# Will this change to a Trainium2 kernel pass its check?

The kernel runs 3 model parts in a row (gpt2xl, stablelm, starcoder3) on the 8 cores of one Trainium2 chip. It is written with Tile and Bass and kept as a source tree under src/, which a build step joins into one file. The check builds it, runs it in the instruction-level simulator with the race detector on, and compares the outputs with a reference. The source before the change passes.

## The change

~~~diff
--- a/src/schedule.py
+++ b/src/schedule.py
@@ -112,18 +112,17 @@
         s.last(m.act, m.warm, m.minus_half)
         for n in range(4):
             down2.chunk(m, s, 1, n, m.bank[4 + n])
+        warm.keep(m, s, m.bank[3], 12)
         mark = enter3.rows(m, s, m.bank[0:4])
-        m.sp.wait(mark)
         ready = enter3.centre(m, s, mark)
-        warm.keep(m, s, m.bank[7], 10)
-    exchanges.store_y0(m, 1)
+        warm.keep(m, s, m.bank[7], 6)
     return ready
 def starcoder3(m, x):
     ready = stablelm_down(m, x)
     down2.scatter(m, x, 1)
     with section(m, "project3") as s:
         h3 = enter3.turn(m, s, ready, m.bank[0])
-        warm.keep(m, s, m.bank[7], 6)
+        warm.keep(m, s, m.bank[7], 5)
         project3.run(m, s, h3, m.bank[1])
         output3.residual(m, s)
     project3.scatter(m, x)
@@ -132,13 +131,15 @@
             down2.finish(m, s, n, m.bank[2 + n])
         warm.keep(m, s, m.bank[7], 6)
     down2.send(m, x)
-    down2.store(m)
-    with section(m, "attend3") as s:
+    with section(m, "scores3") as s:
         past, new = m.bank[1:3], m.bank[3]
         turned = rotary3.key(m, s)
         views, marks = scores3.past_scores(m, s, rotary3.query(m, s, m.bank[0]), past)
         new_mark = scores3.new_scores(m, s, rotary3.key_columns(m, s, m.bank[4], turned), new)
+        m.sp.wait(new_mark)
         warm.keep(m, s, m.bank[7], 2)
+    exchanges.store_y0(m, 1)
+    with section(m, "values3") as s:
         mark = scores3.minus_max(m, s, views, marks, new_mark, new, past, m.bank[0])
         warm.keep(m, s, m.bank[7], 2)
         marks = scores3.exponentials(m, s, views, mark, new, past)
@@ -147,7 +148,8 @@
         warm.keep(m, s, m.bank[7], 12)
     values3.gather(m, x)
     with section(m, "output3") as s:
-        output3.run(m, s, m.bank[6])
+        m.sp.wait(output3.run(m, s, m.bank[6]))
+    down2.store(m)
     output3.send(m, x)
 def phase(m, sems, outs, *stages):
     with exchange.opened(m, outs, sems) as cc:
--- a/src/starcoder3/output.py
+++ b/src/starcoder3/output.py
@@ -14,6 +14,7 @@
     mark = m.dve.tick(v.tensor_tensor(m.y3, high, m.y3f, ALU.add))
     bank.freed = (mark,)
     s.last(m.dve, m.y3, m.y3f, m.x3b, bank.f32)
+    return marks[0]
 def residual(m, s):
     m.pool.tick(m.nc.gpsimd.tensor_tensor(m.x3b, m.x3own, m.bo3w, ALU.add))
     s.last(m.pool, m.x3b, m.x3own, m.bo3w)
~~~

## Review

Nothing has been printed yet beyond the diff, which moves store_y0 and down2.store, splits attend3 into scores3 and values3, and moves or adds waits on m.sp. Which files does src/ hold?

~~~text
$ wc -l src/*
    1 src/NAME
    1 src/__init__.py
  206 src/build.py
    1 src/common/__init__.py
   36 src/common/arena.py
   42 src/common/consts.py
   32 src/common/exchange.py
   42 src/common/flip.py
   24 src/common/gemm.py
   48 src/common/lines.py
   37 src/common/norm.py
   21 src/common/stream.py
   17 src/common/tables.py
    7 src/common/warm.py
    1 src/gpt2xl/__init__.py
   29 src/gpt2xl/attention.py
   16 src/gpt2xl/config.py
   17 src/gpt2xl/down.py
   20 src/gpt2xl/exchanges.py
   18 src/gpt2xl/finish.py
   52 src/gpt2xl/front.py
   23 src/gpt2xl/loads.py
   17 src/gpt2xl/norm1.py
   24 src/gpt2xl/norm2.py
   25 src/gpt2xl/pads.py
   41 src/gpt2xl/plan.py
   35 src/gpt2xl/project.py
   35 src/gpt2xl/qkv.py
   81 src/gpt2xl/scores.py
   21 src/gpt2xl/up.py
   36 src/gpt2xl/vectors.py
   30 src/main.py
  170 src/schedule.py
    1 src/stablelm/__init__.py
    9 src/stablelm/config.py
   36 src/stablelm/down.py
   39 src/stablelm/enter.py
   27 src/stablelm/hidden.py
   19 src/stablelm/plan.py
    1 src/starcoder3/__init__.py
    7 src/starcoder3/config.py
   19 src/starcoder3/constants.py
   57 src/starcoder3/enter.py
   17 src/starcoder3/keys.py
   22 src/starcoder3/output.py
   51 src/starcoder3/plan.py
   15 src/starcoder3/project.py
   43 src/starcoder3/rotary.py
   65 src/starcoder3/scores.py
   26 src/starcoder3/values.py
 1660 total
~~~

The listing named 50 files, with schedule.py at 170 lines. What do the stages of schedule.py before, inside and after the changed region do, and in which order?

~~~text
$ cat -n src/schedule.py | sed -n '91,170p'
91	    exchanges.send_y0(m, x, 1)
92	    with section(m, "hidden_b") as s:
93	        names = ((m.w3[:, :, 0:384], "w_q"), (m.w3[:, :, 384:416], "w_k"), (m.w3[:, :, 416:448], "w_v"))
94	        weights(m, s, [(t, "starcoder3_" + name) for t, name in names])
95	        wide = lambda name: m.ins["starcoder3_" + name][None, :].partition_broadcast(24)
96	        m.stream.load(s, m.b3w, [(m.b3w[:, a:a + n], wide(name)) for a, name, n in ((0, "b_q", 384), (384, "b_k", 32), (416, "b_v", 32))])
97	        m.stream.load(s, m.bo3w, [(m.bo3w, wide("b_o"))])
98	        for f in range(3, c2.FT):
99	            hidden2.run(m, s, f, m.bank[4 + 2 * (f % 2):6 + 2 * (f % 2)])
100	        down2.pad(m, s)
101	def stablelm_down(m, x):
102	    for n in range(4):
103	        with section(m, f"down2_{n}") as s:
104	            if not n:
105	                weights(m, s, [(m.wo3, "starcoder3_w_o")])
106	            down2.chunk(m, s, 0, n, m.bank[n])
107	        if n % 2:
108	            enter3.gather_parts(m, x, n // 2)
109	    down2.scatter(m, x, 0)
110	    with section(m, "rows3") as s:
111	        m.act.tick(m.nc.scalar.activation(m.warm, m.minus_half, mybir.ActivationFunctionType.Exp))
112	        s.last(m.act, m.warm, m.minus_half)
113	        for n in range(4):
114	            down2.chunk(m, s, 1, n, m.bank[4 + n])
115	        mark = enter3.rows(m, s, m.bank[0:4])
116	        m.sp.wait(mark)
117	        ready = enter3.centre(m, s, mark)
118	        warm.keep(m, s, m.bank[7], 10)
119	    exchanges.store_y0(m, 1)
120	    return ready
121	def starcoder3(m, x):
122	    ready = stablelm_down(m, x)
123	    down2.scatter(m, x, 1)
124	    with section(m, "project3") as s:
125	        h3 = enter3.turn(m, s, ready, m.bank[0])
126	        warm.keep(m, s, m.bank[7], 6)
127	        project3.run(m, s, h3, m.bank[1])
128	        output3.residual(m, s)
129	    project3.scatter(m, x)
130	    with section(m, "finish2") as s:
131	        for n in range(4):
132	            down2.finish(m, s, n, m.bank[2 + n])
133	        warm.keep(m, s, m.bank[7], 6)
134	    down2.send(m, x)
135	    down2.store(m)
136	    with section(m, "attend3") as s:
137	        past, new = m.bank[1:3], m.bank[3]
138	        turned = rotary3.key(m, s)
139	        views, marks = scores3.past_scores(m, s, rotary3.query(m, s, m.bank[0]), past)
140	        new_mark = scores3.new_scores(m, s, rotary3.key_columns(m, s, m.bank[4], turned), new)
141	        warm.keep(m, s, m.bank[7], 2)
142	        mark = scores3.minus_max(m, s, views, marks, new_mark, new, past, m.bank[0])
143	        warm.keep(m, s, m.bank[7], 2)
144	        marks = scores3.exponentials(m, s, views, mark, new, past)
145	        warm.keep(m, s, m.bank[7], 4)
146	        values3.run(m, s, marks, m.bank[4], m.bank[5])
147	        warm.keep(m, s, m.bank[7], 12)
148	    values3.gather(m, x)
149	    with section(m, "output3") as s:
150	        output3.run(m, s, m.bank[6])
151	    output3.send(m, x)
152	def phase(m, sems, outs, *stages):
153	    with exchange.opened(m, outs, sems) as cc:
154	        x = exchange.Phase(m, cc)
155	        for stage in stages:
156	            stage(m, x)
157	        assert x.used == sems
158	def run(m):
159	    prologue(m)
160	    front.run(m)
161	    with section(m, "vectors") as s:
162	        loads.owned(m, s)
163	        keys3.load(m, s, m.Kn, "k_past")
164	        consts.turned(m, s, m.stage1c, m.cols1, 30, 33, m.bank[6])
165	        consts.turned(m, s, m.stage2, m.cols2, 0, 80, m.bank[7])
166	    phase(m, 6, [m.mixown, m.mix24], gpt2xl_attention)
167	    phase(m, 2, m.h2T, gpt2xl_middle)
168	    gpt2xl_up(m)
169	    phase(m, 11, [*m.recv, m.h1T, m.y0odd, *m.y0all], gpt2xl_down, stablelm_up)
170	    phase(m, 13, [*m.p16, *m.p8, *m.recv2, m.q72, m.kn, m.vn, m.mixall, m.y1all, m.y2], starcoder3)
~~~

The listing shows two enter.py files, and schedule.py calls enter3, whose module is not yet known. What do the functions of the starcoder3 enter.py wait for and write?

~~~text
$ cat -n src/starcoder3/enter.py | sed -n '1,57p'
1	from concourse import bass, mybir
2	from src.common import norm
3	from src.common.consts import rows_of
4	from src.starcoder3 import config as c
5	ALU = mybir.AluOpType
6	def gather_parts(m, x, n):
7	    x.gather(m.p16[n], m.part2[n][1:33:2, :], "R p n -> S (R p) n")
8	    x.gather(m.p8[n], m.part2[n][33:49:2, :], "R p n -> S (R p) n")
9	def gather_residual(m, x):
10	    x.gather(m.y0odd, m.y0[65:80:2, :], "R p n -> S (R p) n")
11	def rows(m, s, banks):
12	    nc, one, odd = m.nc, m.ident[0:24, 0:24], m.y0odd[0:24, :]
13	    for n, bank in enumerate(banks):
14	        a = 512 * n
15	        ps, cut = bank.f32[0:24, :], min(512, 1600 - a)
16	        m.pe.wait(*bank.freed)
17	        half = slice(a % 1024, a % 1024 + 512)
18	        nc.tensor.matmul(ps, rows_of(m, 0, 24), m.p16[n // 2][:, half], start=True, stop=False)
19	        nc.tensor.matmul(ps, m.pick8, m.p8[n // 2][:, half], start=False, stop=False)
20	        if cut < 512:
21	            nc.tensor.matmul(ps[:, cut:512], one, odd[:, 0:512 - cut], start=False, stop=False)
22	        m.act.wait(m.pe.tick(nc.tensor.matmul(ps[:, 0:cut], one, odd[:, a:a + cut], start=False, stop=True)))
23	        s.last(m.pe, bank.f32, m.pick, m.pick8, m.p16[n // 2], m.p8[n // 2], m.y0odd, m.ident)
24	        mark = m.act.tick(nc.scalar.copy(m.x3[:, a:a + 512], ps))
25	        bank.freed = (mark,)
26	        s.last(m.act, bank.f32, m.x3)
27	        m.dve.wait(mark)
28	        mark = m.dve.tick(nc.vector.bn_stats(m.st3[:, n, :], m.x3[:, a:a + 512]))
29	    s.last(m.dve, m.x3, m.st3)
30	    return mark
31	def centre(m, s, mark):
32	    root, mark = norm.scales(m, s, m.mv3, c.EPS, norm.aggregate(m, s, m.st3, m.mv3, 4, mark, again=2))
33	    ready = [norm.centred(m, s, line, m.xhat3[:, a:b], m.x3[:, a:b], m.mv3, one)
34	             for line, a, b, one in ((m.dve, 0, 1408, root), (m.act, 1408, 2048, mark))]
35	    m.pool.wait(*ready)
36	    whole = m.pool.tick(m.nc.gpsimd.tensor_copy(m.x3[:, 2048:3072], m.x3[:, 0:1024]))
37	    s.last(m.pool, m.x3)
38	    m.stream.load(s, m.x3own, [(m.x3own, m.x3[:, bass.ds(m.pid * 384, 384)])], whole, reads=(m.x3,))
39	    return ready
40	def turn(m, s, ready, bank):
41	    nc = m.nc
42	    ps = bank.bf16[:, 0:384].rearrange("p (k t) -> p k t", k=16)
43	    m.pe.wait(*ready, *bank.freed)
44	    for k in range(16):
45	        inst = nc.tensor.transpose(ps[:, k, :], m.xhat3[:, 128 * k:128 * k + 128], m.ident[0:24, 0:24])
46	    m.dve.wait(m.pe.tick(inst))
47	    s.last(m.pe, m.xhat3, m.ident, bank.f32)
48	    marks = []
49	    for k, n in ((0, 16), (16, 8)):
50	        gain = m.cols2[:, 32 + k:32 + k + n].unsqueeze(2).to_broadcast([128, n, 24])
51	        marks.append(m.dve.tick(nc.vector.tensor_tensor(m.gained3[:, k:k + n, :], ps[:, 0:n, :], gain, ALU.mult)))
52	    bank.freed = (marks[-1],)
53	    m.dve.wait(marks[-1])
54	    bias = m.cols2[:, 56:80].unsqueeze(2).to_broadcast([128, 24, 24])
55	    mark = m.dve.tick(nc.vector.tensor_tensor(m.h3T, m.gained3, bias, ALU.add))
56	    s.last(m.dve, bank.f32, m.gained3, m.h3T, m.cols2)
57	    return mark
~~~

What do tick, wait, last and section do?

~~~text
$ cat -n src/common/lines.py | sed -n '1,48p'
1	from contextlib import contextmanager
2	class Line:
3	    def __init__(self, m, name, engine, step=1):
4	        self.name, self.e, self.sem, self.step = name, engine, m.tc.alloc_semaphore("line_" + name), step
5	        self.n, self.seen, self.part = 0, {}, None
6	    def tick(self, inst):
7	        inst.then_inc(self.sem, self.step)
8	        self.n += self.step
9	        return self, self.n, self.part
10	    def wait(self, *marks):
11	        for mark in marks:
12	            if mark is None or mark[2] != self.part or self.seen.get(mark[0].name, 0) >= mark[1]:
13	                continue
14	            self.seen[mark[0].name] = mark[1]
15	            self.e.wait_ge(mark[0].sem, mark[1])
16	    def mark(self):
17	        return self, self.n, self.part
18	    def settle(self):
19	        self.wait(self.mark())
20	class Section:
21	    def __init__(self, m, serial):
22	        self.m, self.ends, self.serial = m, {}, serial
23	    def last(self, line, *tensors):
24	        for t in tensors:
25	            name = t.tensor.name
26	            self.ends.setdefault(name, [self.m.arena.whole[name], {}])[1][line.name] = (line, line.n)
27	    def fill(self, done):
28	        for t, by in self.ends.values():
29	            for line, n in by.values():
30	                done.setdefault((line.sem, n), []).append(t)
31	        for line in self.m.lines:
32	            if line.n:
33	                done.setdefault((line.sem, line.n), [])
34	@contextmanager
35	def section(m, name):
36	    done, s = {}, Section(m, m.sections)
37	    m.sections += 1
38	    for line in m.lines:
39	        line.n, line.seen, line.part = 0, {}, s.serial
40	    with m.tc.tile_critical(name=name, done=done):
41	        yield s
42	        s.fill(done)
43	def make(m):
44	    nc = m.nc
45	    m.sections = 0
46	    m.pe, m.act, m.dve, m.pool, m.sp = (
47	        Line(m, n, e) for n, e in (("pe", nc.tensor), ("act", nc.scalar), ("dve", nc.vector), ("pool", nc.gpsimd), ("sp", nc.sync)))
48	    m.lines = [m.pe, m.act, m.dve, m.pool, m.sp]
~~~

Which semaphores do the exchanges use, and how does the consumer learn of their end?

~~~text
$ cat -n src/common/exchange.py | sed -n '1,32p'
1	from concourse import mybir
2	from concourse.replica_groups import get_cc_xor_peer_info
3	CHIP = [list(range(8))]
4	class Phase:
5	    def __init__(self, m, cc):
6	        self.m, self.cc, self.used = m, cc, 0
7	    def slot(self):
8	        self.used += 1
9	        return self.cc.sems[self.used - 1]
10	    def gather(self, out, src, pattern, **sizes):
11	        sem = self.slot()
12	        inc = self.cc.remote_dma_broadcast_einops(out, src, remote_sem=sem, repeat=pattern, sizes=sizes)
13	        self.cc.wait_inc(sem, inc, acquire=[out])
14	    def scatter(self, out, src, pattern, **sizes):
15	        sem = self.slot()
16	        inc = self.cc.remote_dma_broadcast_einops(out, src, remote_sem=sem, rearrange=pattern, sizes=sizes)
17	        self.cc.wait_inc(sem, inc, acquire=[out])
18	    def to_rank0(self, out, src):
19	        cc, sem, m = self.cc, self.slot(), self.m
20	        peers = [get_cc_xor_peer_info(rank, rank) for rank in range(1, 8)]
21	        for arm in m.tc.SwitchCoreId([mybir.EngineType.Pool]):
22	            rank = arm.logical % 8
23	            if rank:
24	                peer = get_cc_xor_peer_info(arm.logical, rank, node_id_4=arm.node_id_4)
25	                cc.remote_dma(out[rank], src, remote_sem=sem, pid=peer.peer_pid, routing_id=peer.peer_routing_id,
26	                              dma_engine_mask=peer.peer_dma_mask)
27	            else:
28	                cc.wait_entry_barrier(synchronizes=[out])
29	                cc.wait_inc(sem, sum(p.peer_dma_mask.bit_count() for p in peers), acquire=[out])
30	        m.nc.sync.dma_start(out[0], src)
31	def opened(m, outs, sems):
32	    return m.tc.collective(replica_groups=CHIP, sems=sems, shared_outs=outs)
~~~

The load in enter3.centre goes through m.stream.load with reads=(m.x3,), whose body is not yet printed. On which queue does stream.load issue, and does it wait on m.sp?

~~~text
$ cat -n src/common/stream.py | sed -n '1,21p'
1	from src.common.lines import Line
2	RING = 8
3	class Stream:
4	    def __init__(self, m):
5	        self.m, self.n = m, 0
6	        self.slots = [Line(m, f"load{i}", None, step=16) for i in range(RING)]
7	        m.lines += self.slots
8	    def load(self, s, dst, parts, *after, reads=(), by=None):
9	        slot, line = self.slots[self.n % RING], by or self.m.sp
10	        self.n += 1
11	        if slot.n:
12	            line.wait(slot.mark())
13	        line.wait(*after)
14	        for to, src in parts:
15	            mark = slot.tick(line.e.dma_start(to, src))
16	        s.last(slot, dst, *reads)
17	        return mark
18	def tiled(dst, src):
19	    n, rest = divmod(src.shape[0], 128)
20	    parts = [(dst[:, 0:n, :], src[0:n * 128, :].rearrange("(k p) n -> p k n", p=128))]
21	    return parts + ([(dst[0:rest, n, :], src[n * 128:, :])] if rest else [])
~~~

The places of y0all, y1all, x3own and the third model's tiles have not been printed yet. Which tiles does the starcoder3 plan place?

~~~text
$ cat -n src/starcoder3/plan.py | sed -n '1,51p'
1	from src.common.arena import F32
2	from src.starcoder3 import config as c
3	def place(m):
4	    p = m.arena.place
5	    m.KT3 = p("KT3", "A", 24576, [128, c.PAIRS, c.NJ, 128])
6	    m.Kn = p("Kn", "E", 0, [128, c.PAIRS, c.NJ, 128])
7	    m.V3 = p("V3", "E", 0, [128, c.PAIRS, c.NJ, 128])
8	    m.y0odd = p("y0odd", "B", 16896, [64, 1600])
9	    m.w3 = p("w3", "B", 20800, [128, c.KT, 448])
10	    m.wo3 = p("wo3", "C", 0, [128, c.KT, 384])
11	    m.p16 = [p(f"p16{n}", "D", 2048 * n, [128, 1024]) for n in range(2)]
12	    m.p8 = [p(f"p8{n}", "D", 4096 + 2048 * n, [64, 1024]) for n in range(2)]
13	    m.y2 = p("y2", "E", 0, [24, 8, 384])
14	    m.x3 = p("x3", "D", 8192, [24, c.D])
15	    m.xhat3 = p("xhat3", "D", 14336, [24, 2048])
16	    m.y3 = p("y3", "D", 0, [24, 384])
17	    m.x3own = p("x3own", "D", 1024, [24, 384])
18	    m.x3b = p("x3b", "H", 0, [24, 384], F32)
19	    m.y3f = p("y3f", "H", 1536, [24, 384], F32)
20	    m.mixc = p("mixc", "D", 18432, [128, 24, 24])
21	    m.h3T = p("h3T", "G", 8192, [128, c.KT, 24])
22	    m.q3 = p("q3", "B", 0, [24, 448], F32)
23	    m.q72 = p("q72", "B", 1792, [72, 128], F32)
24	    m.kn = p("kn", "B", 2304, [3, 256], F32)
25	    m.vn = p("vn", "B", 3328, [3, 256], F32)
26	    m.vnb = p("vnb", "B", 4352, [3, 256])
27	    m.turn = [p(f"turn{i}", "B", 4864 + 512 * i, [72, 128], F32) for i in range(2)]
28	    m.turn += [p(f"turn{i}", "D", i * 1024, [3, 256], F32) for i in (2, 3)]
29	    m.qr = p("qr", "B", 5888, [72, 128])
30	    m.kr = p("kr", "B", 6144, [3, 256])
31	    m.qT3 = p("qT3", "B", 6656, [128, 72])
32	    m.kT3 = p("kT3", "B", 6816, [128, 2, 3])
33	    m.mx3 = [p(f"mx3{i}", "B", 6848 + 160 * i, [128, 72]) for i in range(3)]
34	    m.snb = p("snb", "B", 7328, [3, 72])
35	    m.diag = p("diag", "B", 7488, [72, 72])
36	    m.neg72 = p("neg72", "B", 7648, [72, 1], F32)
37	    m.bo3w = p("bo3w", "B", 7680, [24, 384])
38	    m.P3 = p("P3", "G", 0, [128, c.NJ, c.NS])
39	    m.pnew = p("pnew", "G", 1600, [3, 72])
40	    m.mixT3 = p("mixT3", "G", 1792, [128, 72])
41	    m.rs = p("rs", "G", 1984, [128, 72], F32)
42	    m.mixall = p("mixall", "G", 2304, [128, 8, 72])
43	    m.b3w = p("b3w", "F", 17792, [24, 448])
44	    m.gained3 = p("gained3", "D", 4096, [128, c.KT, 24], F32)
45	    m.mv3 = p("mv3", "K", 2272, [24, 4], F32)
46	    m.cosb = p("cosb", "K", 3040, [72, 64])
47	    m.sinb = p("sinb", "K", 3168, [72, 64])
48	    m.ss = p("ss", "K", 3296, [72, 2, 64], F32)
49	    m.st3 = p("st3", "K", 1952, [24, 6, 6], F32)
50	    m.pick8 = p("pick8", "K", 3808, [64, 24])
51	    m.mask3 = p("mask3", "K", 3872, [3, 2, 3, 12])
~~~

Removing m.sp.wait(mark) leaves the wait on whole as the guard of the x3own load in enter3.centre, which the D zone places inside p16[0]. The change waits for new_mark from scores3.new_scores on m.sp and closes the section after one more warm.keep. What do the functions of scores.py wait for and write?

~~~text
$ cat -n src/starcoder3/scores.py | sed -n '1,65p'
1	from concourse import mybir
2	from src.starcoder3 import config as c
3	ACT = mybir.ActivationFunctionType
4	ALU = mybir.AluOpType
5	AX = mybir.AxisListType
6	SPLIT = (7, 4)
7	def past_scores(m, s, ready, past):
8	    marks, views = [], []
9	    m.pe.wait(ready)
10	    for i, n in enumerate(SPLIT):
11	        view = past[i].f32[:, 0:72 * n].rearrange("p (j n) -> p j n", n=72)
12	        m.pe.wait(*past[i].freed)
13	        for j in range(n):
14	            for a in range(c.PAIRS):
15	                inst = m.nc.tensor.matmul(view[:, j, 12 * a:12 * a + 12], m.KT3[:, a, 7 * i + j, :], m.qT3[:, 12 * a:12 * a + 12],
16	                                          start=j == 0 and a == 0, stop=False, skip_group_check=True)
17	        marks.append(m.pe.tick(inst))
18	        views.append(view)
19	    s.last(m.pe, m.KT3, m.qT3, *(b.f32 for b in past))
20	    return views, marks
21	def new_scores(m, s, ready, new):
22	    nc = m.nc
23	    m.pe.wait(ready, *new.freed)
24	    for g in range(2):
25	        nc.tensor.matmul(new.f32[0:3, 36 * g:36 * g + 36], m.kT3[:, g, :], m.qT3[:, 36 * g:36 * g + 36], start=not g, stop=False,
26	                         skip_group_check=True)
27	    mark = m.pe.tick(nc.tensor.matmul(new.f32[0:3, 0:72], m.ident[0:3, 0:3], m.mask3.rearrange("p g t h -> p (g t h)"),
28	                                      start=False, stop=False, skip_group_check=True))
29	    s.last(m.pe, m.qT3, m.kT3, m.ident, m.mask3, new.f32)
30	    return mark
31	def minus_max(m, s, views, marks, new_mark, new, past, turn):
32	    nc, v = m.nc, m.nc.vector
33	    m.act.wait(new_mark)
34	    snb = m.act.tick(nc.scalar.copy(m.snb, new.f32[0:3, 0:72]))
35	    s.last(m.act, m.snb, new.f32)
36	    for i in range(2):
37	        m.dve.wait(marks[i])
38	        mark = m.dve.tick(v.tensor_reduce(m.mx3[i], views[i].rearrange("p j n -> p n j"), AX.X, ALU.max))
39	    m.dve.wait(mark)
40	    mark = m.dve.tick(v.tensor_tensor(m.mx3[2], m.mx3[0], m.mx3[1], ALU.max))
41	    m.pe.wait(snb, mark, *turn.freed)
42	    nc.tensor.transpose(turn.bf16[0:72, 0:128], m.mx3[2], m.ident)
43	    m.dve.wait(m.pe.tick(nc.tensor.transpose(turn.bf16[0:72, 128:131], m.snb, m.ident[0:3, 0:3])))
44	    mark = m.dve.tick(v.tensor_reduce(m.neg72, turn.bf16[0:72, 0:131], AX.X, ALU.max, negate=True))
45	    turn.freed = (mark,)
46	    m.dve.wait(mark)
47	    mark = m.dve.tick(v.tensor_scalar(m.diag, m.ident[0:72, 0:72], m.neg72, None, ALU.mult))
48	    s.last(m.pe, m.mx3[2], m.snb, m.ident, turn.f32)
49	    s.last(m.dve, m.neg72, m.diag, m.ident, turn.f32, *m.mx3, *(b.f32 for b in past))
50	    return mark
51	def exponentials(m, s, views, mark, new, past):
52	    nc, out = m.nc, []
53	    m.pe.wait(mark)
54	    for i, n in enumerate(SPLIT):
55	        m.act.wait(m.pe.tick(nc.tensor.matmul(views[i], m.ones[0:72, :], m.diag.unsqueeze(1).to_broadcast([72, n, 72]),
56	                                              start=False, stop=True, skip_group_check=True)))
57	        out.append(m.act.tick(nc.scalar.activation(m.P3[:, 7 * i:7 * i + n, :], views[i], ACT.Exp, scale=c.SCALE)))
58	        past[i].freed = (out[-1],)
59	    ps = new.f32[0:3, 0:72]
60	    m.act.wait(m.pe.tick(nc.tensor.matmul(ps, m.ones[0:72, 0:3], m.diag, start=False, stop=True, skip_group_check=True)))
61	    out.append(m.act.tick(nc.scalar.activation(m.pnew, ps, ACT.Exp, scale=c.SCALE)))
62	    new.freed = (out[-1],)
63	    s.last(m.pe, m.ones, m.diag, new.f32, *(b.f32 for b in past))
64	    s.last(m.act, m.P3, m.pnew, new.f32, *(b.f32 for b in past))
65	    return out
~~~

minus_max, which the change puts in values3, takes marks and new_mark made in scores3, and Line.wait skips a mark of another section, so values3 drops the waits on marks from scores3. Where are y0all and y1all placed and used?

~~~text
$ grep -rnE 'y0all|y1all' src
src/schedule.py:169:    phase(m, 11, [*m.recv, m.h1T, m.y0odd, *m.y0all], gpt2xl_down, stablelm_up)
src/schedule.py:170:    phase(m, 13, [*m.p16, *m.p8, *m.recv2, m.q72, m.kn, m.vn, m.mixall, m.y1all, m.y2], starcoder3)
src/common/tables.py:16:    m.y0all = [m.nc.dram_tensor(f"y0all{n}", [8, rows, 1600], BF16)[:, :, :] for n, rows in enumerate((32, 64))]
src/common/tables.py:17:    m.y1all = m.nc.dram_tensor("y1all", [256, 2048], BF16)[:, :]
src/gpt2xl/exchanges.py:16:    x.to_rank0(m.y0all[n], m.y0[lo:hi, :])
src/gpt2xl/exchanges.py:19:        m.nc.sync.dma_start(m.outs[0][128 * b:128 * b + 128, :].rearrange("(r a) n -> r a n", r=8), m.y0all[n][:, 16 * i:16 * i + 16, :],
src/stablelm/down.py:34:    x.gather(m.y1all, m.y1[OWN, :], "R (j a) n -> S (j R a) n", j=2)
src/stablelm/down.py:36:    m.nc.sync.dma_start(m.outs[1], m.y1all[0:192, :], cond=m.pid == 0, max_dma_last_dim=2048)
~~~

One store reads y0all, which x.to_rank0 fills, and the other reads y1all, which x.gather fills. Line.wait drops marks of another section, and section hands done to m.tc.tile_critical, so order between sections rests on that. Where do the pages define tile_critical and its done argument?

~~~text
$ grep -rnE tile_critical docs
(library or docs, not printed)
~~~

The greps place y0all and y1all as dram_tensor in tables.py lines 16 and 17, so no SBUF place is at stake for them; the hits in docs include 02-tile.md lines 118 and 140. What does a section wait for at entry, and how does done release its readers?

~~~text
$ cat -n docs/trainium-docs/programming-models/02-tile.md | sed -n '108,175p'
(library or docs, not printed)
~~~

The tiles that a section lists in done are those given to s.last (lines.py 23 to 30). Does rotary.py list banks 0 and 4 and its tiles for every engine in scores3?

~~~text
$ cat -n src/starcoder3/rotary.py | sed -n '1,43p'
1	from concourse import mybir
2	from src.starcoder3 import config as c
3	ALU = mybir.AluOpType
4	def turned(m, s, line, out, src, n, tmps, *ready):
5	    v, h = line.e, src.shape[1]
6	    t1, t2 = (t[0:n, 0:h * 128].rearrange("p (h b e) -> p h b e", h=h, b=2) for t in tmps)
7	    line.wait(*ready)
8	    v.tensor_tensor(t1, src, m.cosb[0:n, :].unsqueeze(1).unsqueeze(2).to_broadcast([n, h, 2, 64]), ALU.mult)
9	    for b in range(2):
10	        mark = line.tick(v.tensor_tensor(t2[:, :, b, :], src[:, :, 1 - b, :], m.ss[0:n, b, :].unsqueeze(1).to_broadcast([n, h, 64]), ALU.mult))
11	    line.wait(mark)
12	    mark = line.tick(v.tensor_tensor(out, t1, t2, ALU.add))
13	    s.last(line, out, src, m.cosb, m.ss, *tmps)
14	    return mark
15	def query(m, s, bank):
16	    halves = lambda t: t.rearrange("p (h b e) -> p h b e", h=1, b=2)
17	    q = turned(m, s, m.dve, halves(m.qr), halves(m.q72), 72, m.turn[0:2])
18	    tp = bank.bf16[:, 0:72]
19	    m.pe.wait(q, *bank.freed)
20	    m.dve.wait(m.pe.tick(m.nc.tensor.transpose(tp, m.qr, m.ident[0:72, 0:72])))
21	    s.last(m.pe, m.qr, m.ident, bank.f32)
22	    for g in range(2):
23	        dst = m.qT3.rearrange("p (g t r h) -> p g t r h", g=2, t=3, r=4)[:, g]
24	        mark = m.dve.tick(m.nc.vector.tensor_copy(dst, tp[:, 36 * g:36 * g + 36].rearrange("p (r t h) -> p t r h", r=4, t=3)))
25	    bank.freed = (mark,)
26	    s.last(m.dve, m.qT3, bank.f32)
27	    return mark
28	def key(m, s):
29	    halves = lambda t: t.rearrange("p (h b e) -> p h b e", h=2, b=2)
30	    m.pool.tick(m.nc.gpsimd.tensor_copy(m.vnb, m.vn))
31	    s.last(m.pool, m.vnb, m.vn)
32	    return turned(m, s, m.pool, halves(m.kr), halves(m.kn), 3, m.turn[2:4])
33	def key_columns(m, s, bank, ready):
34	    tp = bank.bf16
35	    m.pe.wait(ready, *bank.freed)
36	    for g in range(2):
37	        inst = m.nc.tensor.transpose(tp[:, 4 * g:4 * g + 3], m.kr[:, 128 * g:128 * g + 128], m.ident[0:3, 0:3])
38	    m.act.wait(m.pe.tick(inst))
39	    s.last(m.pe, m.kr, m.ident, bank.f32)
40	    mark = m.act.tick(m.nc.scalar.copy(m.kT3, tp[:, 0:8].rearrange("p (g t) -> p g t", g=2)[:, :, 0:3]))
41	    bank.freed = (mark,)
42	    s.last(m.act, m.kT3, bank.f32)
43	    return mark
~~~

The section split moves values3.run and its marks into values3; banks 0 to 4 and vnb are listed in rotary.py and scores.py. Does the changed kernel finish with the right outputs?

## Verdict

1. The change drops the SP wait in rows3, adds a warm-up on bank 3, delays both stores and splits attend3.
2. x3own (D 1024) lies inside p16[0] (D 0 to 2048), and SP formerly waited for the bn_stats mark. Its load still waits for whole (enter.py 35 to 38): Pool waited for the DVE and ACT centring marks, and ACT had waited for the PE tick of each of the four banks (line 22). Closed.
3. The split weighs most: lines.py 12 drops marks from scores3 in values3. With done=, where later code depends on what the body did with a tile that is listed, Tile makes that code wait for the tile's value; listing true values is the kernel's part (02-tile.md 153, 168). Banks 0 to 4 and vnb are listed in rotary.py and scores.py, on PE, DVE, ACT and Pool. Closed.
4. SP waits for new_mark and marks[0] in their own sections. A semaphore race is unlikely.
5. The stores read DRAM tensors (tables.py 16, 17), which exchange.py 13 and 29 name in acquire=. Deadlock unlikely.
6. Still open: the collective's exit and gemm.py were not read, and drains are unshown; these likely do not matter.

Forecast: passes.

## The check

~~~text
tile_stack_gpt2xl_stablelm_starcoder3.py: 43 modules, 1496 lines
Relative error of output 0 in the simulator: 3.959e-03
Relative error of output 1 in the simulator: 5.572e-03
Relative error of output 2 in the simulator: 6.179e-03
1 passed
~~~

## What the pass rests on

The run answered that the changed kernel passes, with relative errors of 3.959e-03, 5.572e-03 and 6.179e-03. The old m.sp.wait(mark) stood ahead of the x3own load, and its removal leaves the wait on whole in enter.py line 38. Does the kernel still pass when that load no longer waits for whole?

With m.sp.wait(mark) gone, whole is the mark on which line 38 of src/starcoder3/enter.py lets SP load x3own. It guards two things: x3 must be written by the ACT copies and the Pool copy before SP reads it, and PE must have read p16[0] before x3own at D 1024 overwrites part of its bytes from D 0. Without it SP likely reads x3 while the bytes still belong to an earlier tensor of zone D, such as one of recv, because the order within a section's body is left to the kernel's own waits (02-tile.md 118).

~~~diff
--- a/src/starcoder3/enter.py
+++ b/src/starcoder3/enter.py
@@ -35,7 +35,7 @@
     m.pool.wait(*ready)
     whole = m.pool.tick(m.nc.gpsimd.tensor_copy(m.x3[:, 2048:3072], m.x3[:, 0:1024]))
     s.last(m.pool, m.x3)
-    m.stream.load(s, m.x3own, [(m.x3own, m.x3[:, bass.ds(m.pid * 384, 384)])], whole, reads=(m.x3,))
+    m.stream.load(s, m.x3own, [(m.x3own, m.x3[:, bass.ds(m.pid * 384, 384)])], reads=(m.x3,))
     return ready
 def turn(m, s, ready, bank):
     nc = m.nc
~~~

Bad read: the x3own load on SP likely reads x3 before ACT and Pool have written it, and the read check reports bytes potentially conflicting with another tensor or uninitialized. A RaceCondition on the same bytes is the less likely message.

~~~text
tile_stack_gpt2xl_stablelm_starcoder3.py: 43 modules, 1496 lines
E   concourse.bass_interp.WorkerFailure: Worker process crashed during simulation: 1 (exit code 1), 2 (exit code 1), 3 (exit code 1), 4 (exit code 1), 5 (exit code 1), 6 (exit code 1), 7 (exit code 1)
E   Worker 1 raised RuntimeError: Attempt to read data for sbuf tensor timed_kernel/x3_203 (id: 116) accessed memory that's potentially conflicting with
E     - timed_kernel/recv2_111 (debug: Some(OpDebugInfo(OpDebugInfoData { op_name: None, tensorizer_id: None, filename: Some("tile_stack_gpt2xl_stablelm_starcoder3.py"), lineno: Some(37), bass_funcname: Some("common_arena__Arena.place"), kernel_name: Some("test_tile_stack_gpt2xl_stablelm_starcoder3:timed_kernel"), 
E    [len(self.mem_ids) = 157]
E   caused by RuntimeError: in instruction I-4018: OpDebugInfo(OpDebugInfoData { op_name: None, tensorizer_id: None, filename: Some("tile_stack_gpt2xl_stablelm_starcoder3.py"), lineno: Some(104), bass_funcname: Some("common_stream__Stream.load"), kernel_name: Some("test_tile_stack_gpt2xl_stablelm_starcoder3:timed_kernel"), 
E   (The other workers' errors are in this exception's `raised`, and on stderr.)
1 failed
~~~

## Why

In src/starcoder3/enter.py, the load of x3own on the SP queue waits for whole, the mark of Pool's copy within x3. Pool itself waits for both centring marks, and ACT's centring comes after its copies into x3. SP's wait for whole remains after the change drops m.sp.wait(mark) from rows3, and the changed kernel passed. With the wait for whole removed too, worker 1 failed in Stream.load: its read of x3 met bytes potentially conflicting with the tensor named recv2. The run bears out the guard of that read; it does not isolate x3own's overwrite of p16[0], the section split, the moved stores or the warm-up on bank 3. In these runs, the x3own load held when it waited for the mark of Pool's copy within x3, and failed without that wait.

Read before the verdict: src/schedule.py:91-170, src/starcoder3/enter.py:1-57, src/common/lines.py:1-48, src/common/exchange.py:1-32, src/common/stream.py:1-21, src/starcoder3/plan.py:1-51, src/starcoder3/scores.py:1-65, docs/trainium-docs/programming-models/02-tile.md:108-175, src/starcoder3/rotary.py:1-43.
